# Will this change to a Trainium2 kernel pass its check?

The kernel runs 3 model parts in a row (lintf, moonenc, read2) on the 8 cores of one Trainium2 chip. It is written with Tile and Bass and kept as a source tree under src/, which a build step joins into one file. The check builds it, runs it in the instruction-level simulator with the race detector on, and compares the outputs with a reference. The source before the change passes.

## The change

~~~diff
--- a/src/lintf/merge.py
+++ b/src/lintf/merge.py
@@ -14,9 +14,10 @@
         mm.chain(pe, banks.bank(K.pairs, n)[:96, :], [(K.c.ident1[:], L.xo[:, 512 * n : 512 * n + 512])], stop=False)
 def columns(K):
     pe, act, c = K.pe, K.act, K.c
+    pe.wait_ge(K.vec, 2)
     for n in ("l.b_mup", "m.g_a0", "m.g_m0", "m.g_a1", "m.g_m1"):
         pe.wait_ge(K.ring[N[n] % RING], 16 * (N[n] // RING + 1))
-    up, gains = banks.half(K.pairs, 2)[:, :8], banks.half(K.pairs, 3)[: MC.KP, :16]
+    up, gains = banks.half(K.pairs, 6)[:, :8], banks.half(K.pairs, 7)[: MC.KP, :16]
     vectors.turn(pe, c, up, C.VEC_UP, 1, 512, 4)
     vectors.turn(pe, c, gains, MC.VEC, 4, MC.D, MC.KB).then_inc(K.vec, 1)
     act.wait_ge(K.vec, 3)
--- a/src/lintf/mix.py
+++ b/src/lintf/mix.py
@@ -1,17 +1,18 @@
 from src.common import banks, exchange, mm
 from src.common.names import AF, OP, P
 from src.lintf.project import DONE, V
-PE = {"scores": (1, 5), "k": (3, 7), "states": (4, 9), "out": (8, 10), "turned": (11, 12)}
+PE = {"k": (1, 6), "scores": (2, 7), "states": (4, 9), "out": (5, 10), "turned": (11, 12)}
 AC = {"k": (1, 4), "states": (3, 6), "turned": (7, 8)}
 TURNED_K = (range(3), range(3, 5))
 SLOTS = (range(3), range(3, 5))
-SCORES, OUT, TURNED = ((4, 6), (4, 5)), (2, 6), (3, 7)
+KTURN, SCORES, OUT, TURNED = (2, 0), ((3, 0), (4, 5)), (2, 6), (3, 7)
 def turned_k(K, g):
     pe, act, L, M = K.pe, K.act, K.l, K.lm
     tiles = TURNED_K[g]
-    out = banks.half(K.pairs, 0)
-    pe.wait_ge(M.dv1, DONE[g]["k"])
-    pe.wait_ge(*((M.ac2, AC["k"][0]) if g else (M.ac1, 18)))
+    out = banks.half(K.pairs, KTURN[g])
+    pe.wait_ge(M.dv1, DONE[1]["k"] if g else 27)
+    if g:
+        pe.wait_ge(M.dv2, 2)
     mm.turn(pe, K.c.ident, [(out[:, n * P : (n + 1) * P], L.kT[:, c * P : (c + 1) * P]) for n, c in enumerate(tiles)]).then_inc(M.pe2, 1)
     act.wait_ge(M.pe2, PE["k"][g])
     dst = L.ktok[:, tiles[0] : tiles[-1] + 1, :].rearrange("p c e -> p (c e)")
@@ -19,7 +20,8 @@
 def scores(K, g):
     pe, L, M = K.pe, K.l, K.lm
     pe.wait_ge(M.dv1, DONE[g]["q"])
-    pe.wait_ge(*((M.dv2, 2) if g else (M.ac1, V[0])))
+    if g == 0:
+        pe.wait_ge(M.ac1, 16)
     for i in range(3):
         tok = slice((3 * g + i) * P, (3 * g + i + 1) * P)
         for h in range(2):
@@ -40,8 +42,7 @@
     act.wait_ge(K.made, 11)
     pe.wait_ge(M.ac2, AC["k"][g])
     pe.wait_ge(M.ac1, V[g])
-    if g:
-        pe.wait_ge(M.ac2, AC["states"][0])
+    pe.wait_ge(*((M.ac2, AC["states"][0]) if g else (M.ac1, 18)))
     acc = banks.bank(K.pairs, 1)
     for s in slots:
         out = acc[:, (s - slots[0]) * 130 : (s - slots[0] + 1) * 130]
@@ -56,8 +57,6 @@
     pe, L, M = K.pe, K.l, K.lm
     pe.wait_ge(M.dv2, 2 * g + 2)
     pe.wait_ge(M.ac1, V[g])
-    if g == 0:
-        pe.wait_ge(K.vec, 5)
     for i in range(3 * g, 3 * g + 3):
         tok = slice(i * P, (i + 1) * P)
         out = banks.bank(K.pairs, OUT[g])[:, (i % 3) * 130 : (i % 3 + 1) * 130]
--- a/src/lintf/program.py
+++ b/src/lintf/program.py
@@ -16,46 +16,46 @@
     norm1.rows(K)
     norm1.turns(K, 0)
     norm1.columns(K)
-    spin(7, 3)
     norm1.turns(K, 1)
-    spin(7, 1)
+    merge.columns(K)
     norm1.turns(K, 2)
-    spin(7, 2)
+    spin(4, 2)
     norm1.out(K, 0, K.act, range(8))
     project.sums(K, 0, "kqv")
     project.elu_act(K, 0)
     project.elu_dve(K, 0, "k")
     for i in range(3, 6):
         norm1.turns(K, i)
-    spin(7, 2)
+    spin(7, 3)
     norm1.out(K, 1, K.dve, range(4, 8))
     norm1.out(K, 1, K.act, range(4))
     project.v_out(K, 0)
     project.elu_dve(K, 0, "q")
-    project.sums(K, 1, "kq")
-    mix.scores(K, 0)
+    def between():
+        mix.turned_k(K, 0)
+        mix.scores(K, 0)
+    project.sums(K, 1, "kq", between)
     for h in range(2):
         mix.masked(K, 0, h)
-    mix.turned_k(K, 0)
+    mix.states(K, 0)
     project.elu_act(K, 1)
     project.sums(K, 1, "v")
-    mix.states(K, 0)
     project.v_out(K, 1)
-    project.elu_dve(K, 1, "k")
-    project.elu_dve(K, 1, "q")
-    merge.columns(K)
+    mix.outputs(K, 0)
+    for s in "kq":
+        project.elu_dve(K, 1, s)
+    mix.turned_k(K, 1)
     mix.scores(K, 1)
     for h in range(2):
         mix.masked(K, 1, h)
-    mix.turned_k(K, 1)
-    mix.outputs(K, 0)
     mix.states(K, 1)
     mix.divided(K, 0)
-    spin(3, 1)
+    spin(7, 1)
     mix.outputs(K, 1)
     mix.divided(K, 1)
     mix.turned(K, 0)
     merge.residual(K)
+    spin(5, 2)
     mix.turned(K, 1)
     mix.send(K)
 def run(K):
--- a/src/lintf/project.py
+++ b/src/lintf/project.py
@@ -16,12 +16,12 @@
     ones = K.c.ones[row, :].unsqueeze(1).to_broadcast([1, 3, P])
     acc = {s: banks.bank(K.pairs, BANKS[g][s])[:, : C.HALF] for s in names}
     if g == 0:
-        pe.wait_ge(K.vec, 2)
+        pe.wait_ge(K.vec, 5)
         for s in names:
             for n in ("b_" + s, "w" + s):
                 pe.wait_ge(K.ring[N["l." + n] % RING], 16 * (N["l." + n] // RING + 1))
     else:
-        pe.wait_ge(M.dv2 if "v" in names else M.dv1, 2 if "v" in names else DONE[0]["k"])
+        pe.wait_ge(M.ac1 if "v" in names else M.dv1, V[0] if "v" in names else DONE[0]["k"])
     for s in names:
         bias = K.c.rows[row, BIAS[s] : BIAS[s] + P]
         out = acc[s].rearrange("p (i t) -> p i t", i=3)
--- a/src/order.py
+++ b/src/order.py
@@ -1,7 +1,10 @@
+EARLY = ("l.g_a", "l.b_a", "l.g_m", "l.b_m", "l.b_mup", "m.g_a0", "m.g_m0", "m.g_a1", "m.g_m1")
+FIRST = (
+    "l.x0", "l.x1", "l.x2", "l.x3", "l.b_k", "l.b_q", "l.b_v", "l.wk", "l.wq", "l.x4", "l.wv", "l.x5",
+    "l.b_o", "l.wo0", "l.wo1", "l.wu0", "l.wu1", "l.wd", "l.b_mdown", "m.b_dn",
+)
 OWN = ("l.xo", "m.cos", "m.sin")
 REST = (
-    "l.x0", "l.x1", "l.x2", "l.g_a", "l.b_a", "l.g_m", "l.b_m", "l.b_k", "l.b_q", "l.b_v", "l.wk", "l.wq", "l.x3", "l.wv", "l.x4", "l.x5",
-    "l.b_mup", "m.g_a0", "m.g_m0", "m.g_a1", "m.g_m1", "l.b_o", "l.b_mdown", "m.b_dn", "l.wo0", "l.wo1", "l.wu0", "l.wu1", "l.wd",
     ("lm", "land_mix", 16), ("lm", "out_mix", 16), "m.up0", "m.b_up0",
     ("lm", "land_h3", 16), ("lm", "out_h", 64), "r.tab0", "m.wq0", "m.wk0", "m.wv0",
     ("lm", "land_p3", 16), ("lm", "out_p", 64), "m.wo0", "r.tab1",
@@ -10,6 +13,5 @@
     ("mm", "land_qkv1", 16), ("mm", "out_qkv1", 32), "m.dn1", "r.g_m", "r.g_out", "r.tab3",
     ("mm", "land_mix1", 16), ("mm", "out_mix1", 16), "r.tab4", "r.gate", "r.up", "r.tab5", "r.wd",
 )
-_NAMES = [x for x in REST if isinstance(x, str)]
-N = {name: n for n, name in enumerate(_NAMES[:16] + list(OWN) + _NAMES[16:])}
+N = {name: n for n, name in enumerate(EARLY + FIRST + OWN + tuple(x for x in REST if isinstance(x, str)))}
 
--- a/src/schedule.py
+++ b/src/schedule.py
@@ -28,11 +28,12 @@
     K.ins = {n: {k[len(n) + 1 :]: v for k, v in ins.items() if k.startswith(n + "_")} for n in ("lintf", "moonenc", "read2")}
     return K
 def weights(K):
-    pid = K.act.partition_id()
-    own = lintf_loads.own(K.l, K.ins["lintf"], pid) | moonenc_loads.own(K.c, K.ins["moonenc"], pid)
-    stream.run(K.act, K, order.OWN, order.N, own)
     loads = lintf_loads.loads(K.l, K.c, K.ins["lintf"]) | moonenc_loads.loads(K.m, K.c, K.ins["moonenc"]) | read2_loads.loads(K.r, K.ins["read2"])
-    stream.run(K.sp, K, order.REST, order.N, loads)
+    stream.run(K.act, K, order.EARLY, order.N, loads)
+    stream.run(K.sp, K, order.FIRST, order.N, loads)
+    pid = K.sp.partition_id()
+    loads |= lintf_loads.own(K.l, K.ins["lintf"], pid) | moonenc_loads.own(K.c, K.ins["moonenc"], pid)
+    stream.run(K.sp, K, order.OWN + order.REST, order.N, loads)
 def spread_results(K, y0, y1):
     K.pool.wait_ge(K.rm.land_h2, 16)
     exchange.gather(K.pool, y0[:, :, :], K.l.y[:], K.rm.land_y0, K.rm.sent, "R p f -> S R p f")
~~~

## Review

The diff moves PE counts, banks and waits in src/lintf/mix.py, and drops the K.vec wait in outputs. This look starts from that hunk: which bank does each stage write, which count does each wait name, and who reads the banks KTURN, SCORES and OUT afterwards?

~~~text
$ cat -n src/lintf/mix.py | sed -n '1,80p'
1	from src.common import banks, exchange, mm
2	from src.common.names import AF, OP, P
3	from src.lintf.project import DONE, V
4	PE = {"scores": (1, 5), "k": (3, 7), "states": (4, 9), "out": (8, 10), "turned": (11, 12)}
5	AC = {"k": (1, 4), "states": (3, 6), "turned": (7, 8)}
6	TURNED_K = (range(3), range(3, 5))
7	SLOTS = (range(3), range(3, 5))
8	SCORES, OUT, TURNED = ((4, 6), (4, 5)), (2, 6), (3, 7)
9	def turned_k(K, g):
10	    pe, act, L, M = K.pe, K.act, K.l, K.lm
11	    tiles = TURNED_K[g]
12	    out = banks.half(K.pairs, 0)
13	    pe.wait_ge(M.dv1, DONE[g]["k"])
14	    pe.wait_ge(*((M.ac2, AC["k"][0]) if g else (M.ac1, 18)))
15	    mm.turn(pe, K.c.ident, [(out[:, n * P : (n + 1) * P], L.kT[:, c * P : (c + 1) * P]) for n, c in enumerate(tiles)]).then_inc(M.pe2, 1)
16	    act.wait_ge(M.pe2, PE["k"][g])
17	    dst = L.ktok[:, tiles[0] : tiles[-1] + 1, :].rearrange("p c e -> p (c e)")
18	    act.activation(dst, out[:, : len(tiles) * P], AF.Copy).then_inc(M.ac2, 1)
19	def scores(K, g):
20	    pe, L, M = K.pe, K.l, K.lm
21	    pe.wait_ge(M.dv1, DONE[g]["q"])
22	    pe.wait_ge(*((M.dv2, 2) if g else (M.ac1, V[0])))
23	    for i in range(3):
24	        tok = slice((3 * g + i) * P, (3 * g + i + 1) * P)
25	        for h in range(2):
26	            rows = slice(64 * h, 64 * h + 64)
27	            out = banks.bank(K.pairs, SCORES[g][h])[:, i * P : (i + 1) * P]
28	            m = pe.matmul(out, L.kT[rows, tok], L.qT[rows, tok], start=True, stop=True, skip_group_check=True)
29	            if i == 2:
30	                m.then_inc(M.pe2, 1)
31	def masked(K, g, h):
32	    dve, L, M = K.dve, K.l, K.lm
33	    dve.wait_ge(M.pe2, PE["scores"][g] + h)
34	    src = banks.bank(K.pairs, SCORES[g][h])[:, : 3 * P].rearrange("p (i t) -> p i t", t=P)
35	    mask = K.c.mask[:].unsqueeze(1).to_broadcast([P, 3, P])
36	    dve.tensor_tensor(L.A[:, h, 3 * g : 3 * g + 3, :], src, mask, OP.mult).then_inc(M.dv2, 1)
37	def states(K, g):
38	    pe, act, L, M = K.pe, K.act, K.l, K.lm
39	    slots = SLOTS[g]
40	    act.wait_ge(K.made, 11)
41	    pe.wait_ge(M.ac2, AC["k"][g])
42	    pe.wait_ge(M.ac1, V[g])
43	    if g:
44	        pe.wait_ge(M.ac2, AC["states"][0])
45	    acc = banks.bank(K.pairs, 1)
46	    for s in slots:
47	        out = acc[:, (s - slots[0]) * 130 : (s - slots[0] + 1) * 130]
48	        last = mm.chain(pe, out, [(L.ktok[:, c, :], L.va[:, c].rearrange("p h e -> p (h e)")) for c in range(s + 1)])
49	    last.then_inc(M.pe2, 1)
50	    act.wait_ge(M.pe2, PE["states"][g])
51	    src = acc[:, : len(slots) * 130].rearrange("p (s e) -> p s e", e=130)
52	    for h in range(2):
53	        rows, cols = slice(64 * h, 64 * h + 64), slice(65 * h, 65 * h + 65)
54	        act.activation(L.state[rows, slots[0] : slots[-1] + 1, cols], src[rows, :, cols], AF.Copy).then_inc(M.ac2, 1)
55	def outputs(K, g):
56	    pe, L, M = K.pe, K.l, K.lm
57	    pe.wait_ge(M.dv2, 2 * g + 2)
58	    pe.wait_ge(M.ac1, V[g])
59	    if g == 0:
60	        pe.wait_ge(K.vec, 5)
61	    for i in range(3 * g, 3 * g + 3):
62	        tok = slice(i * P, (i + 1) * P)
63	        out = banks.bank(K.pairs, OUT[g])[:, (i % 3) * 130 : (i % 3 + 1) * 130]
64	        for h in range(2):
65	            last = mm.chain(pe, out[:, 65 * h : 65 * h + 65], [(L.A[:, h, i, :], L.va[:, i, h, :])], start=h == 0, stop=i == 0)
66	        if i in (1, 4):
67	            pe.wait_ge(M.ac2, AC["states"][g])
68	        if i:
69	            last = mm.chain(pe, out, [(L.qT[:, tok], L.state[:, i - 1, :])], start=False)
70	    last.then_inc(M.pe2, 1)
71	def divided(K, g):
72	    dve, L, M = K.dve, K.l, K.lm
73	    dve.wait_ge(M.pe2, PE["out"][g])
74	    tiles = slice(3 * g, 3 * g + 3)
75	    out = banks.bank(K.pairs, OUT[g])[:, :390].rearrange("p (i h e) -> p i h e", i=3, h=2)
76	    den = L.den[:, tiles, :]
77	    dve.tensor_scalar(den, out[:, :, :, 64], 1e-6, None, OP.add).then_inc(M.dv2, 1)
78	    dve.wait_ge(M.dv2, 3 * g + 5)
79	    dve.reciprocal(den, den).then_inc(M.dv2, 1)
80	    dve.wait_ge(M.dv2, 3 * g + 6)
~~~

src/lintf/mix.py lines 9-70 show the banks, counts and the waits on M.dv1, M.ac1 and M.dv2, but not who raises M.dv1 and M.ac1. The diff edits src/lintf/project.py and mix.py line 3 imports DONE and V from it. Which instructions there raise M.ac1 to 16, 18 and V, and M.dv1 to 27 and DONE, and in which banks?

~~~text
$ cat -n src/lintf/project.py | sed -n '1,80p'
1	from src.common import banks
2	from src.common.names import AF, OP, P
3	from src.common.stream import RING
4	from src.lintf import config as C
5	from src.order import N
6	BANKS = ({"q": 4, "k": 5, "v": 6}, {"q": 7, "k": 5, "v": 6})
7	SUMS = ({"k": 4, "q": 5, "v": 6}, {"k": 10, "q": 11, "v": 12})
8	RELU = ({"k": 11, "q": 12}, {"k": 20, "q": 21})
9	DONE = ({"k": 25, "q": 30}, {"k": 31, "q": 32})
10	V = (19, 24)
11	BIAS = {"q": 0, "k": P, "v": 2 * P}
12	ORDER = (range(8), (4, 0, 5, 1, 6, 2, 7, 3))
13	def sums(K, g, names, meanwhile=None):
14	    pe, L, M = K.pe, K.l, K.lm
15	    row = slice(C.ROW_QK, C.ROW_QK + 1)
16	    ones = K.c.ones[row, :].unsqueeze(1).to_broadcast([1, 3, P])
17	    acc = {s: banks.bank(K.pairs, BANKS[g][s])[:, : C.HALF] for s in names}
18	    if g == 0:
19	        pe.wait_ge(K.vec, 2)
20	        for s in names:
21	            for n in ("b_" + s, "w" + s):
22	                pe.wait_ge(K.ring[N["l." + n] % RING], 16 * (N["l." + n] // RING + 1))
23	    else:
24	        pe.wait_ge(M.dv2 if "v" in names else M.dv1, 2 if "v" in names else DONE[0]["k"])
25	    for s in names:
26	        bias = K.c.rows[row, BIAS[s] : BIAS[s] + P]
27	        out = acc[s].rearrange("p (i t) -> p i t", i=3)
28	        left, right = (K.c.ones[row, :], bias.unsqueeze(1).to_broadcast([1, 3, P])) if s == "v" else (bias, ones)
29	        pe.matmul(out, left, right, start=True, stop=False, skip_group_check=True)
30	    for n, j in enumerate(ORDER[g]):
31	        if n == 4 and meanwhile:
32	            meanwhile()
33	        if g == 0:
34	            pe.wait_ge(M.ac1, 3 + j)
35	        elif "k" in names:
36	            pe.wait_ge(M.ac1 if j < 4 else M.dv1, 15 + j if j < 4 else 22 + j)
37	        stop = n == 7
38	        for s in names:
39	            w = {"q": L.wq, "k": L.wk, "v": L.wv}[s][:, j, :]
40	            if s != "v":
41	                last = pe.matmul(acc[s], w, L.hT[:, j, g * C.HALF : (g + 1) * C.HALF], start=False, stop=stop, skip_group_check=True)
42	            else:
43	                for i in range(3):
44	                    tokens = L.hT[:, j, g * C.HALF + i * P : g * C.HALF + (i + 1) * P]
45	                    last = pe.matmul(acc[s][:, i * P : (i + 1) * P], tokens, w, start=False, stop=stop, skip_group_check=True)
46	            if stop:
47	                last.then_inc(M.pe1, 1)
48	def elu_act(K, g):
49	    act, L, M = K.act, K.l, K.lm
50	    for s in "kq":
51	        act.wait_ge(M.pe1, SUMS[g][s])
52	        if g == 1:
53	            act.wait_ge(M.dv1, DONE[0][s])
54	        src = banks.bank(K.pairs, BANKS[g][s])[:, : C.HALF]
55	        act.activation(L.e[:, "qk".index(s), :], src, AF.Relu, scale=-1.0).then_inc(M.ac1, 1)
56	    for s in "kq":
57	        e = L.e[:, "qk".index(s), :]
58	        act.wait_ge(M.ac1, RELU[g][s])
59	        act.activation(e, e, AF.Exp, scale=-1.0).then_inc(M.ac1, 1)
60	def elu_dve(K, g, s):
61	    dve, L, M = K.dve, K.l, K.lm
62	    out = (L.qT if s == "q" else L.kT)[:, g * C.HALF : (g + 1) * C.HALF]
63	    src = banks.bank(K.pairs, BANKS[g][s])[:, : C.HALF]
64	    dve.wait_ge(M.ac1, RELU[g][s] + 2)
65	    dve.scalar_tensor_tensor(out, src, 1.0, L.e[:, "qk".index(s), :], OP.add, OP.max).then_inc(M.dv1, 1)
66	def v_out(K, g):
67	    act, L, M = K.act, K.l, K.lm
68	    act.wait_ge(M.pe1, SUMS[g]["v"])
69	    act.wait_ge(K.made, 11)
70	    src = banks.bank(K.pairs, BANKS[g]["v"])[:, : C.HALF].rearrange("p (i h e) -> p i h e", i=3, h=2)
71	    act.activation(L.va[:, 3 * g : 3 * g + 3, :, 0:64], src, AF.Copy).then_inc(M.ac1, 1)
~~~

project.py lines 35-71 raise M.ac1 in elu_act and v_out and M.dv1 in elu_dve; counts 16, 18 and 27 come from elsewhere. mix.py lines 12 and 27 and project.py line 17 go through banks.half and banks.bank. Where do K.vec, K.ring, RING, spin, half, bank and each other M.ac1 or M.dv1 increment stand in the tree?

~~~text
$ grep -rnE 'K\.vec|K\.ring|RING|def spin|def half|def bank|then_inc\(M\.(ac1|dv1|pe1)|def run\(|def turn\(' src
src/schedule.py:23:    K.pairs, K.ring, K.c = banks.place(nc), stream.ring(tc), Consts(nc)
src/schedule.py:24:    K.made, K.vec, K.end, K.end2, K.gone, K.gone2 = (tc.alloc_semaphore(n) for n in ("made", "vec", "end", "end2", "gone", "gone2"))
src/schedule.py:54:def run(tc, ins, outs):
src/common/mm.py:6:def turn(pe, ident, pairs):
src/common/warm.py:2:def spin(pe, ident, bank, count):
src/common/banks.py:4:def bank(pairs, k):
src/common/banks.py:6:def half(pairs, k):
src/common/stream.py:1:RING = 16
src/common/stream.py:3:    return [tc.alloc_semaphore(f"load{k}") for k in range(RING)]
src/common/stream.py:4:def run(queue, K, names, numbers, loads):
src/common/stream.py:11:        if n >= RING:
src/common/stream.py:12:            queue.wait_ge(K.ring[n % RING], 16 * (n // RING))
src/common/stream.py:13:        queue.dma_start(*loads[name]).then_inc(K.ring[n % RING], 16)
src/common/vectors.py:2:def turn(pe, c, psum, at, n, width, blocks):
src/moonenc/mlp.py:3:from src.common.stream import RING
src/moonenc/mlp.py:9:    K.pe.wait_ge(K.ring[n % RING], 16 * (n // RING + 1))
src/moonenc/project.py:3:from src.common.stream import RING
src/moonenc/project.py:10:        pool.wait_ge(K.ring[N["m." + n] % RING], 16 * (N["m." + n] // RING + 1))
src/moonenc/project.py:23:        pe.wait_ge(K.ring[load % RING], 16 * (load // RING + 1))
src/moonenc/attend.py:80:def run(K, l):
src/moonenc/attend.py:81:    def spin(count):
src/moonenc/program.py:13:def run(K):
src/moonenc/program.py:15:    def spin(bank, count):
src/read2/readout.py:98:def run(K):
src/read2/mlp.py:3:from src.common.stream import RING
src/read2/mlp.py:8:    engine.wait_ge(K.ring[n % RING], 16 * (n // RING + 1))
src/read2/fill.py:3:from src.common.stream import RING
src/read2/fill.py:22:        pe.wait_ge(K.ring[load % RING], 16 * (load // RING + 1))
src/read2/program.py:5:    def spin(count):
src/lintf/norm1.py:3:from src.common.stream import RING
src/lintf/norm1.py:9:        pe.wait_ge(K.ring[N["l." + n] % RING], 16 * (N["l." + n] // RING + 1))
src/lintf/norm1.py:11:    vectors.turn(pe, c, psum, C.VEC, 4, C.D, 8).then_inc(K.vec, 1)
src/lintf/norm1.py:12:    act.wait_ge(K.vec, 1)
src/lintf/norm1.py:13:    vectors.out(act, c.cols[:, :32], psum, 4, 8).then_inc(K.vec, 1)
src/lintf/norm1.py:16:    dve.wait_ge(K.ring[n % RING], 16 * (n // RING + 1))
src/lintf/norm1.py:17:    norm.moments(dve, L.st[:, i % 2], L.x[:, i, :], C.D).then_inc(M.dv1, 1)
src/lintf/norm1.py:24:        dve.bn_aggr(mv, L.st[:, i % 2]).then_inc(M.dv1, 1)
src/lintf/norm1.py:26:        dve.tensor_scalar(var, var, C.EPS, None, OP.add).then_inc(M.dv1, 1)
src/lintf/norm1.py:33:            norm.minus(dve, L.nmr[:, i : i + 1], mean, rstd).then_inc(M.dv1, 1)
src/lintf/norm1.py:35:            norm.center_act(act, L.xh[:, i, :], L.x[:, i, :], L.nmr[:, i : i + 1], rstd).then_inc(M.ac1, 1)
(69 lines in all)
~~~

The grep shows stream.py lines 11-13 with a ring of 16 and norm1.py lines 11-35 raising K.vec, M.dv1 and M.ac1; its list stopped at 40 of 69 lines, so it is incomplete. From src/lintf/norm1.py: which banks do columns and turns write, which engine reads them, and at which M.ac1 and M.dv1 counts are they freed?

~~~text
$ cat -n src/lintf/norm1.py | sed -n '1,70p'
1	from src.common import banks, mm, norm, vectors
2	from src.common.names import AF, OP
3	from src.common.stream import RING
4	from src.lintf import config as C
5	from src.order import N
6	def columns(K):
7	    pe, act, c = K.pe, K.act, K.c
8	    for n in ("g_a", "b_a", "g_m", "b_m"):
9	        pe.wait_ge(K.ring[N["l." + n] % RING], 16 * (N["l." + n] // RING + 1))
10	    psum = banks.half(K.pairs, 5)
11	    vectors.turn(pe, c, psum, C.VEC, 4, C.D, 8).then_inc(K.vec, 1)
12	    act.wait_ge(K.vec, 1)
13	    vectors.out(act, c.cols[:, :32], psum, 4, 8).then_inc(K.vec, 1)
14	def stats(K, i):
15	    dve, L, M, n = K.dve, K.l, K.lm, N[f"l.x{i}"]
16	    dve.wait_ge(K.ring[n % RING], 16 * (n // RING + 1))
17	    norm.moments(dve, L.st[:, i % 2], L.x[:, i, :], C.D).then_inc(M.dv1, 1)
18	def rows(K):
19	    dve, pool, act, L, M = K.dve, K.pool, K.act, K.l, K.lm
20	    stats(K, 0)
21	    for i in range(C.TILES):
22	        mv, mean, var, rstd = L.mv[:, i], L.mv[:, i, 0:1], L.mv[:, i, 1:2], L.rstd[:, i : i + 1]
23	        dve.wait_ge(M.dv1, max(4 * i, 1))
24	        dve.bn_aggr(mv, L.st[:, i % 2]).then_inc(M.dv1, 1)
25	        dve.wait_ge(M.dv1, 4 * i + 2)
26	        dve.tensor_scalar(var, var, C.EPS, None, OP.add).then_inc(M.dv1, 1)
27	        pool.wait_ge(M.dv1, 4 * i + 3)
28	        norm.inverse(pool, rstd, var, K.c.half[:]).then_inc(M.po1, 1)
29	        if i < 5:
30	            stats(K, i + 1)
31	        dve.wait_ge(M.po1, i + 1)
32	        if i < 2:
33	            norm.minus(dve, L.nmr[:, i : i + 1], mean, rstd).then_inc(M.dv1, 1)
34	            act.wait_ge(M.dv1, 4 * i + 5)
35	            norm.center_act(act, L.xh[:, i, :], L.x[:, i, :], L.nmr[:, i : i + 1], rstd).then_inc(M.ac1, 1)
36	        else:
37	            if i > 2:
38	                dve.wait_ge(M.pe1, i - 2)
39	            norm.center(dve, L.xh[:, i % 3, :], L.x[:, i, :], mean, rstd).then_inc(M.dv1, 1)
40	def turns(K, i):
41	    pe, L, M = K.pe, K.l, K.lm
42	    pe.wait_ge(M.ac1 if i < 2 else M.dv1, i + 1 if i < 2 else min(4 * i + 5, 24))
43	    x = L.xh[:, i % 3, :].rearrange("p (c j) -> p j c", j=8)
44	    for b in range(4):
45	        if i == 3:
46	            pe.wait_ge(M.ac1, 2 * b + 4)
47	        out = banks.half(K.pairs, b)[:, :768].rearrange("p (j i c) -> p j i c", j=2, i=3)
48	        last = mm.turn(pe, K.c.ident, [(out[:, j, i % 3, :], x[:, 2 * b + j, :]) for j in range(2)])
49	    last.then_inc(M.pe1, 1)
50	def out(K, g, engine, blocks):
51	    c, L, M = K.c.cols, K.l, K.lm
52	    engine.wait_ge(K.vec, 2)
53	    engine.wait_ge(M.pe1, 3 if g == 0 else 9)
54	    for j in blocks:
55	        src = banks.half(K.pairs, j // 2)[:, (j % 2) * C.HALF : (j % 2 + 1) * C.HALF]
56	        dst, gain, bias = L.hT[:, j, g * C.HALF : (g + 1) * C.HALF], c[:, C.G_A[j] : C.G_A[j] + 1], c[:, C.B_A[j] : C.B_A[j] + 1]
57	        if engine is K.act:
58	            engine.activation(dst, src, AF.Identity, scale=gain, bias=bias).then_inc(M.ac1, 1)
59	        else:
60	            engine.tensor_scalar(dst, src, gain, bias, OP.mult, OP.add).then_inc(M.dv1, 1)
~~~

norm1.py lines 44-60, with the norm1.out calls for group 1 in the diff, put halves 0-3 under act for blocks 0-3 and dve for 4-7, on M.ac1 15-18 and M.dv1 26-29. Open hazards: banks 0, 2, 3 reused early; halves 6, 7 of columns; dropped K.vec wait; pe2 order; ring on two queues. From the diff's src/lintf/merge.py: who writes and reads the column results and residual banks?

~~~text
$ cat -n src/lintf/merge.py | sed -n '1,65p'
1	from src.common import banks, exchange, mm, norm, vectors
2	from src.common.names import AF, OP
3	from src.common.stream import RING
4	from src.lintf import config as C
5	from src.lintf import mix
6	from src.moonenc import config as MC
7	from src.order import N
8	def residual(K):
9	    pe, L = K.pe, K.l
10	    pe.wait_ge(K.lm.ac2, mix.AC["states"][1])
11	    for n in ("xo", "b_o"):
12	        pe.wait_ge(K.ring[N["l." + n] % RING], 16 * (N["l." + n] // RING + 1))
13	    for n in range(2):
14	        mm.chain(pe, banks.bank(K.pairs, n)[:96, :], [(K.c.ident1[:], L.xo[:, 512 * n : 512 * n + 512])], stop=False)
15	def columns(K):
16	    pe, act, c = K.pe, K.act, K.c
17	    for n in ("l.b_mup", "m.g_a0", "m.g_m0", "m.g_a1", "m.g_m1"):
18	        pe.wait_ge(K.ring[N[n] % RING], 16 * (N[n] // RING + 1))
19	    up, gains = banks.half(K.pairs, 2)[:, :8], banks.half(K.pairs, 3)[: MC.KP, :16]
20	    vectors.turn(pe, c, up, C.VEC_UP, 1, 512, 4)
21	    vectors.turn(pe, c, gains, MC.VEC, 4, MC.D, MC.KB).then_inc(K.vec, 1)
22	    act.wait_ge(K.vec, 3)
23	    vectors.out(act, c.cols[:, C.B_UP : C.B_UP + 4], up, 1, 4).then_inc(K.vec, 1)
24	    vectors.out(act, c.cols[: MC.KP, MC.GAIN : MC.GAIN + 16], gains, 4, MC.KB).then_inc(K.vec, 1)
25	def sums(K):
26	    pe, L, M = K.pe, K.l, K.lm
27	    pe.wait_ge(M.land_mix, 16)
28	    for n in ("wo0", "wo1"):
29	        pe.wait_ge(K.ring[N["l." + n] % RING], 16 * (N["l." + n] // RING + 1))
30	    for n in range(2):
31	        at = slice(512 * n, 512 * n + 512)
32	        mm.chain(pe, banks.bank(K.pairs, n)[:96, :], [(L.mixA[:, r, :], L.wo[:, r, at]) for r in range(8)], start=False).then_inc(M.pe3, 1)
33	def normed(K):
34	    dve, act, pool, L, M = K.dve, K.act, K.pool, K.l, K.lm
35	    half = [banks.bank(K.pairs, n)[:96, :] for n in range(2)]
36	    st, mv, rstd, nmr = L.st[:96, 0], L.mv[:96, 0], L.rstd[:96, 0:1], L.nmr[:96, 0:1]
37	    for n in range(2):
38	        dve.wait_ge(M.pe3, 1 + n)
39	        last = norm.moments(dve, st[:, n : n + 1], half[n], 512)
40	    last.then_inc(M.dv3, 1)
41	    dve.wait_ge(M.dv3, 1)
42	    dve.bn_aggr(mv, st).then_inc(M.dv3, 1)
43	    dve.wait_ge(M.dv3, 2)
44	    dve.tensor_scalar(mv[:, 1:2], mv[:, 1:2], C.EPS, None, OP.add).then_inc(M.dv3, 1)
45	    pool.wait_ge(M.dv3, 3)
46	    norm.inverse(pool, rstd, mv[:, 1:2], K.c.half[:96]).then_inc(M.po3, 1)
47	    dve.wait_ge(M.po3, 1)
48	    norm.minus(dve, nmr, mv[:, 0:1], rstd).then_inc(M.dv3, 1)
49	    norm.center(dve, L.xh2[:, :512], half[0], mv[:, 0:1], rstd).then_inc(M.dv3, 1)
50	    act.wait_ge(M.dv3, 4)
51	    norm.center_act(act, L.xh2[:, 512:], half[1], nmr, rstd).then_inc(M.ac3, 1)
52	def turned(K):
53	    pe, act, dve, L, M, c = K.pe, K.act, K.dve, K.l, K.lm, K.c.cols
54	    pe.wait_ge(M.dv3, 5)
55	    pe.wait_ge(M.ac3, 1)
56	    x = L.xh2[:].rearrange("p (c j) -> p j c", j=8)
57	    for n, blocks in enumerate((range(5), range(5, 8))):
58	        out = banks.half(K.pairs, 2 + n)
59	        mm.turn(pe, K.c.ident, [(out[:, (j % 5) * 96 : (j % 5 + 1) * 96], x[:, j, :]) for j in blocks]).then_inc(M.pe3, 1)
60	    dve.wait_ge(M.pe3, 3)
61	    act.wait_ge(M.pe3, 4)
62	    for j in range(8):
63	        src = banks.half(K.pairs, 2 + j // 5)[:, (j % 5) * 96 : (j % 5 + 1) * 96].rearrange("p (i r) -> p i r", r=16)
64	        gain, bias = c[:, C.G_M[j] : C.G_M[j] + 1], c[:, C.B_M[j] : C.B_M[j] + 1]
65	        if j < 5:
~~~

merge.py lines 10-24 answer: residual uses banks 0 and 1 after M.ac2 6, and act writes the column results to c.cols at C.B_UP and MC.GAIN. That write now lands before norm1.py lines 56-60 read G_A and B_A. Do those column ranges, or the input ranges VEC, VEC_UP and MC.VEC, overlap?

~~~text
$ grep -rnE '\b(G_A|B_A|G_M|B_M|B_UP|GAIN|GAINS|VEC|VEC_UP|KB|KP|HALF|ROW_QK|ROW_\w+) *(,|=)|\(.*VEC.*\) *=|cols *=|self\.(vec|cols|rows|ones|ident)|c\.cols\b' src
src/common/consts.py:7:        self.ident = z.put("ident", [P, P], BF)
src/common/consts.py:8:        self.ident1 = z.put("ident1", [97, 96], BF)
src/common/consts.py:11:        self.ones = z.put("ones", [P, P], BF)
src/common/consts.py:13:        self.vec = z.put("vec", [P, 1024], BF)
src/common/consts.py:14:        self.cols = z.put("cols", [P, 64], F32)
src/common/consts.py:15:        self.rows = z.put("rows", [P, 1024], BF)
src/common/consts.py:19:        pool.memset(self.ones[:], 1.0)
src/common/consts.py:21:        pool.memset(self.ident[:], 0.0).then_inc(made, 1)
src/common/consts.py:23:        pool.affine_select(out=self.ident[:], in_=self.ident[:], compare_op=OP.not_equal, fill=1.0, base=0, pattern=[[-1, P]], channel_multiplier=1).then_inc(made, 1)
src/common/consts.py:28:        pool.tensor_copy(self.ident1[:96], self.ident[:96, :96]).then_inc(made, 1)
src/common/consts.py:30:        pool.memset(self.ident1[96:97], 1.0).then_inc(made, 1)
src/common/consts.py:35:            nc.vector.tensor_reduce(self.pick[:, 80 : 80 + ROWS], self.ident[:].rearrange("p (s r) -> p r s", r=ROWS), AX.X, OP.add).then_inc(made, 1)
src/moonenc/config.py:2:KB, KP, HB = 4, 104, 13
src/moonenc/config.py:7:GAIN, VEC = 32, 32
src/moonenc/mlp.py:17:        mm.turn(pe, K.c.ident, [(out[: C.KP, b * C.OWN : (b + 1) * C.OWN], x[:, 2 * n + b, :]) for b in range(2)]).then_inc(T.peC, 1)
src/moonenc/mlp.py:19:        src, dst = banks.half(K.pairs, 6 * n)[: C.KP, : 2 * C.OWN], M.mT[:, 2 * n : 2 * n + 2, :].rearrange("p b t -> p (b t)")
src/moonenc/plan.py:3:from src.moonenc.config import D, HB, HID, KB, KP, OWN
src/moonenc/plan.py:7:        self.w = {n: z.put("w" + n, [KP, KB, D], BF) for n in "qkvo"}
src/moonenc/plan.py:8:        self.up = z.put("up", [KP + 1, KB, HID], BF)
src/moonenc/plan.py:17:        self.hT = z.put("hT", [KP, KB, OWN], BF)
src/moonenc/plan.py:18:        self.hM = z.put("hM", [KP + 1, KB, OWN], BF)
src/moonenc/plan.py:27:        self.mT = z.put("mT", [KP, KB, OWN], BF)
src/moonenc/normed.py:34:        pairs = [(bank[: C.KP, b * C.OWN : (b + 1) * C.OWN], x[:, 2 * n + b, :]) for b in range(2)]
src/moonenc/normed.py:40:            src, dst = bank[: C.KP, b * C.OWN : (b + 1) * C.OWN], out[: C.KP, 2 * n + b, :]
src/moonenc/normed.py:42:            g = K.c.cols[: C.KP, at : at + 1]
src/read2/config.py:2:KB, KP = 6, 96
src/read2/config.py:4:HALF = 288
src/read2/readout.py:121:        at = slice(n * C.HALF, (n + 1) * C.HALF)
src/read2/mlp.py:40:    turned = [banks.half(K.pairs, n)[: C.KP, :384] for n in range(2)]
src/read2/mlp.py:63:    out = banks.half(K.pairs, 3)[: C.KP, :256]
src/read2/mlp.py:72:        at = slice(n * C.HALF, (n + 1) * C.HALF)
src/read2/mlp.py:99:        at = slice(n * C.HALF, (n + 1) * C.HALF)
src/read2/plan.py:3:from src.read2.config import D, GROUPS, HID, KB, KP, OWN, TILES
src/read2/plan.py:8:        self.gu = z.put("gu", [KP, KB, 2 * HID], BF)
src/read2/plan.py:9:        self.wd = z.put("wd", [KP, 2, D], BF)
src/read2/plan.py:27:        self.hT = z.put("hT", [KP, KB, P], BF)
src/read2/plan.py:30:        self.hidT = z.put("hidT", [KP, 2, P], BF)
src/read2/combine.py:32:        at = slice(n * C.HALF, (n + 1) * C.HALF)
src/lintf/norm1.py:11:    vectors.turn(pe, c, psum, C.VEC, 4, C.D, 8).then_inc(K.vec, 1)
src/lintf/norm1.py:13:    vectors.out(act, c.cols[:, :32], psum, 4, 8).then_inc(K.vec, 1)
(63 lines in all)
~~~

The lines gave moonenc/config.py line 7 (GAIN 32, VEC 32) and consts.py lines 13-14 (vec of P rows, cols of 64), but not the lintf ranges, which stay open. schedule.py line 23 and the grep named src/common's banks, warm, vectors and stream: how are half, bank, spin, turn and out laid on the banks, and what do they wait for?

~~~text
$ grep -rnE 'psum|pairs|pe\.|bank|queue|wait_ge|activation|AF\.' src/common
src/common/mm.py:1:def chain(pe, out, pairs, start=True, stop=True):
src/common/mm.py:2:    pairs = list(pairs)
src/common/mm.py:3:    for n, (lhsT, rhs) in enumerate(pairs):
src/common/mm.py:4:        last = pe.matmul(out, lhsT, rhs, start=start and n == 0, stop=stop and n == len(pairs) - 1, skip_group_check=True)
src/common/mm.py:6:def turn(pe, ident, pairs):
src/common/mm.py:7:    for out, src in pairs:
src/common/mm.py:9:        last = pe.transpose(out, src, ident[:rows, :rows])
src/common/norm.py:13:    return act.activation(out, x, AF.Identity, bias=nmr, scale=rstd)
src/common/warm.py:2:def spin(pe, ident, bank, count):
src/common/warm.py:3:    out = bank.rearrange("p (n c) -> p n c", c=P)
src/common/warm.py:6:        pe.matmul(out, ident[:], rhs, start=True, stop=True)
src/common/banks.py:3:    return [nc.alloc_psum_tensor(f"pair{k}", [P, 2, 512], F32) for k in range(4)]
src/common/banks.py:4:def bank(pairs, k):
src/common/banks.py:5:    return pairs[k // 2][:, k % 2, :]
src/common/banks.py:6:def half(pairs, k):
src/common/banks.py:7:    return pairs[k // 2][:, k % 2, :].bitcast(BF)
src/common/stream.py:4:def run(queue, K, names, numbers, loads):
src/common/stream.py:8:            queue.wait_ge(getattr(getattr(K, marks), semaphore), count)
src/common/stream.py:12:            queue.wait_ge(K.ring[n % RING], 16 * (n // RING))
src/common/stream.py:13:        queue.dma_start(*loads[name]).then_inc(K.ring[n % RING], 16)
src/common/consts.py:22:        pool.wait_ge(made, 2)
src/common/consts.py:25:        pool.wait_ge(made, 4)
src/common/consts.py:29:        pool.wait_ge(made, 7)
src/common/consts.py:31:        pool.wait_ge(made, 8)
src/common/consts.py:33:        nc.vector.wait_ge(made, 8)
src/common/vectors.py:2:def turn(pe, c, psum, at, n, width, blocks):
src/common/vectors.py:6:        out = psum[: width // blocks, j * step : j * step + n]
src/common/vectors.py:7:        last = pe.transpose(out, src[:, j, :], c.ident[at : at + n, at : at + n])
src/common/vectors.py:9:def out(act, cols, psum, n, blocks):
src/common/vectors.py:11:    src = psum[:, : blocks * step].rearrange("p (j v) -> p j v", v=step)[:, :, :n]
src/common/vectors.py:12:    return act.activation(cols.rearrange("p (j v) -> p j v", v=n), src, AF.Copy)
src/common/softmax.py:5:    return act.activation(out, scores, AF.Exp, bias=minus, scale=scale, accum_out=total)
~~~

The ranges of src/lintf/config.py, imported as C by norm1.py line 4, are still unread, and merge.py line 23 writes c.cols at C.B_UP. What are VEC, VEC_UP, B_UP, G_A, B_A, G_M and B_M there, and do they clear the 32 to 48 of moonenc/config.py line 7?

~~~text
$ grep -rnE . src/lintf/config.py
1:D, TILES, KB, EPS = 1024, 6, 8, 1e-5
2:HALF = 384
3:OWN = 96
4:PIECES = ((0, 1), (1, 1), (2, 2), (4, 2))
5:SENDS = ((0, 2), (2, 2), (4, 1), (5, 1))
6:NEXT, LATE_N = 416, 304
7:LATE = ((5, "act"), (7, "act"), (6, "act"), (5, "act"), (7, "dve"), (6, "act"), (5, "dve"), (7, "dve"), (4, "act"), (5, "dve"), (7, "act"), (6, "act"))
8:LATE_WINDOWS = (range(0, 3), range(3, 7), range(7, 10), range(10, 12))
9:G_A, B_A, G_M, B_M = ([4 * j + v for j in range(8)] for v in range(4))
10:B_UP = 48
11:VEC, VEC_UP = 0, 64
12:ROW_O, ROW_D, ROW_QK = 0, 32, 96
~~~

config.py lines 9-11 give B_UP 48, VEC 0 and VEC_UP 64, so the 32-48 gains overlap no lintf column; src/common shows eight banks and spin filling a whole one. Open: spin's argument order, what runs before norm1.rows and after send. From src/lintf/program.py: what surrounds the moved calls, and in which order do the engines enter?

~~~text
$ cat -n src/lintf/program.py | sed -n '1,80p'
1	from src.common import banks, exchange, warm
2	from src.common.names import AF
3	from src.lintf import merge, mix, mlp, norm1, project
4	from src.moonenc import program as moonenc
5	from src.moonenc.project import tables
6	from src.read2 import fill
7	from src.read2.config import WINDOWS
8	def start(K):
9	    K.c.make(K.pool, K.made)
10	    K.pool.memset(K.l.va[:], 1.0).then_inc(K.made, 1)
11	    K.pool.memset(K.l.state[:], 0.0).then_inc(K.made, 1)
12	    exchange.credit(K.pool, K.lm.ready, K.lm.out_ready)
13	    K.c.picker(K.nc, K.made)
14	    K.pe.wait_ge(K.made, 3)
15	def heads(K, spin):
16	    norm1.rows(K)
17	    norm1.turns(K, 0)
18	    norm1.columns(K)
19	    spin(7, 3)
20	    norm1.turns(K, 1)
21	    spin(7, 1)
22	    norm1.turns(K, 2)
23	    spin(7, 2)
24	    norm1.out(K, 0, K.act, range(8))
25	    project.sums(K, 0, "kqv")
26	    project.elu_act(K, 0)
27	    project.elu_dve(K, 0, "k")
28	    for i in range(3, 6):
29	        norm1.turns(K, i)
30	    spin(7, 2)
31	    norm1.out(K, 1, K.dve, range(4, 8))
32	    norm1.out(K, 1, K.act, range(4))
33	    project.v_out(K, 0)
34	    project.elu_dve(K, 0, "q")
35	    project.sums(K, 1, "kq")
36	    mix.scores(K, 0)
37	    for h in range(2):
38	        mix.masked(K, 0, h)
39	    mix.turned_k(K, 0)
40	    project.elu_act(K, 1)
41	    project.sums(K, 1, "v")
42	    mix.states(K, 0)
43	    project.v_out(K, 1)
44	    project.elu_dve(K, 1, "k")
45	    project.elu_dve(K, 1, "q")
46	    merge.columns(K)
47	    mix.scores(K, 1)
48	    for h in range(2):
49	        mix.masked(K, 1, h)
50	    mix.turned_k(K, 1)
51	    mix.outputs(K, 0)
52	    mix.states(K, 1)
53	    mix.divided(K, 0)
54	    spin(3, 1)
55	    mix.outputs(K, 1)
56	    mix.divided(K, 1)
57	    mix.turned(K, 0)
58	    merge.residual(K)
59	    mix.turned(K, 1)
60	    mix.send(K)
61	def run(K):
62	    def spin(bank, count):
63	        warm.spin(K.pe, K.c.ident, banks.bank(K.pairs, bank), count)
64	    start(K)
65	    spin(4, 15)
66	    heads(K, spin)
67	    spin(5, 12)
68	    merge.sums(K)
69	    spin(5, 10)
70	    merge.normed(K)
71	    merge.turned(K)
72	    merge.spread(K)
73	    tables(K)
74	    moonenc.prepare(K)
75	    K.act.preload_act_table(AF.Gelu_apprx_tanh)
76	    spin(4, 15)
77	    mlp.up(K, 0)
78	    mlp.up(K, 1)
79	    for i in (0, 1):
80	        mlp.down(K, i)
~~~

program.py lines 62-63 settle spin's order as bank, then count, and line 14 has PE wait for K.made 3. After send, merge.sums (line 68) and merge.turned (line 71) write banks 0 to 3 again. ktok, A and state, written in mix.py lines 18, 36 and 54, now move earlier for group 0: do L's tiles in src/lintf/plan.py share bytes with x, xh, hT or e?

~~~text
$ grep -rnE . src/lintf/plan.py
1:from src.common.arena import Zone
2:from src.common.names import BF, F32, P
3:class Plan:
4:    def __init__(self, nc):
5:        def zone(name):
6:            return Zone(nc, name, "l")
7:        self.x = zone("x").put("x", [P, 6, 1024], BF)
8:        self.xh = zone("hid").put("xh", [P, 3, 1024], BF)
9:        self.hT = zone("norm").put("hT", [P, 8, 768], BF)
10:        z = zone("qkv")
11:        self.wq, self.wk, self.wv = (z.put(n, [P, 8, P], BF) for n in ("wq", "wk", "wv"))
12:        self.wo = zone("wo").put("wo", [P, 8, 1024], BF)
13:        z = zone("mlp")
14:        self.wd = z.put("wd", [P, 4, 1024], BF)
15:        self.wu = z.put("wu", [P, 8, 512], BF)
16:        self.h2A = zone("x").put("h2A", [P, 6144], BF)
17:        self.got = zone("norm").put("got", [P, 6, 1024], BF)
18:        self.hid = zone("hid").put("hid", [P, 4, 768], BF)
19:        self.part = zone("wo").put("part", [P, 6, 1024], BF)
20:        z = zone("keep")
21:        self.qT = z.put("qT", [P, 768], BF)
22:        self.kT = z.put("kT", [P, 768], BF)
23:        self.e = z.put("e", [P, 2, 384], F32)
24:        self.xh2 = z.put("xh2", [96, 1024], BF, at=3072)
25:        z.at = 6144
26:        self.ktok = z.put("ktok", [P, 5, P], BF)
27:        self.va = z.put("va", [P, 6, 2, 65], BF)
28:        self.A = z.put("A", [P, 2, 6, P], BF)
29:        self.state = z.put("state", [P, 5, 130], BF)
30:        self.mix = z.put("mix", [P, 6, P], BF)
31:        self.mixT = z.put("mixT", [P, 8, 6, 16], BF)
32:        self.mixA = z.put("mixA", [P, 8, 96], BF)
33:        self.xo = z.put("xo", [97, 1024], BF)
34:        self.h2 = z.put("h2", [P, 6, 8, 16], BF)
35:        z.at = 21696
36:        self.x2 = z.put("x2", [96, 1024], F32)
37:        self.y = z.put("y", [96, 1024], BF)
38:        self.st = z.put("st", [P, 2, 2, 6], F32)
39:        self.mv = z.put("mv", [P, 6, 2], F32)
40:        self.rstd = z.put("rstd", [P, 6], F32)
(50 lines in all)
~~~

plan.py lines 20-34 place qT to h2 one after another in zone keep, with xh2 on the first two thirds of e, from 3072, as the one overlap, so ktok, A and state share no byte with x, xh, hT or e. Open: load numbers and destinations under order.N. Where are the renumbered vectors, xo, cos, sin and biases loaded and awaited, and who calls partition_id?

~~~text
$ grep -rnE '"(l\.|m\.)?(cos|sin|xo|b_o|b_dn|b_mdown|b_mup|b_up|g_a|b_a|g_m|b_m|g_a0|g_m1)"|\b(vec|rows|xo|cos|sin)\[|partition_id|wait_ge\(K\.vec|weights\(K|[^_]N\[' src
src/schedule.py:30:def weights(K):
src/schedule.py:31:    pid = K.act.partition_id()
src/schedule.py:61:        weights(K)
src/common/vectors.py:3:    src = c.vec[at : at + n, :width].rearrange("v (p j) -> v j p", j=blocks)
src/order.py:1:OWN = ("l.xo", "m.cos", "m.sin")
src/order.py:3:    "l.x0", "l.x1", "l.x2", "l.g_a", "l.b_a", "l.g_m", "l.b_m", "l.b_k", "l.b_q", "l.b_v", "l.wk", "l.wq", "l.x3", "l.wv", "l.x4", "l.x5",
src/order.py:4:    "l.b_mup", "m.g_a0", "m.g_m0", "m.g_a1", "m.g_m1", "l.b_o", "l.b_mdown", "m.b_dn", "l.wo0", "l.wo1", "l.wu0", "l.wu1", "l.wd",
src/moonenc/mlp.py:8:    n = N["m." + name]
src/moonenc/mlp.py:63:    wait_load(K, "b_dn")
src/moonenc/mlp.py:64:    mm.chain(pe, acc, [(K.c.ones[row, : C.OWN], K.c.rows[row, l * C.D : (l + 1) * C.D])], stop=False)
src/moonenc/project.py:9:    for n in ("cos", "sin"):
src/moonenc/project.py:10:        pool.wait_ge(K.ring[N["m." + n] % RING], 16 * (N["m." + n] // RING + 1))
src/moonenc/project.py:22:        load = N[f"m.w{name}{l}"]
src/moonenc/loads.py:5:    for n, name in enumerate(("cos", "sin")):
src/moonenc/loads.py:11:    out = {"m.b_dn": (c.rows[C.ROW : C.ROW + 1, : 2 * C.D], ins["b_down"][:, :].rearrange("l c -> (l c)")[None, :])}
src/moonenc/loads.py:13:        for k, n in enumerate(("g_a", "g_m")):
src/moonenc/loads.py:15:            out[f"m.{n}{l}"] = c.vec[row : row + 1, : C.D], ins[n][l : l + 1, :]
src/moonenc/loads.py:19:        out[f"m.b_up{l}"] = M.up[C.KP : C.KP + 1, 3, :], ins["b_up"][l : l + 1, :]
src/moonenc/attend.py:34:def weights(K, l, i):
src/moonenc/attend.py:89:        weights(K, l, i)
src/read2/readout.py:41:def weights(K, g):
src/read2/readout.py:103:    weights(K, 0)
src/read2/readout.py:111:            weights(K, g + 1)
src/read2/mlp.py:7:    n = N["r." + name]
src/read2/mlp.py:25:    wait_load(K, dve, "g_m")
src/read2/fill.py:21:        load = N[f"r.tab{g}"]
src/read2/loads.py:11:    for n, name in enumerate(("g_m", "g_out")):
src/lintf/norm1.py:8:    for n in ("g_a", "b_a", "g_m", "b_m"):
src/lintf/norm1.py:9:        pe.wait_ge(K.ring[N["l." + n] % RING], 16 * (N["l." + n] // RING + 1))
src/lintf/norm1.py:12:    act.wait_ge(K.vec, 1)
src/lintf/norm1.py:15:    dve, L, M, n = K.dve, K.l, K.lm, N[f"l.x{i}"]
src/lintf/norm1.py:52:    engine.wait_ge(K.vec, 2)
src/lintf/mix.py:60:        pe.wait_ge(K.vec, 5)
src/lintf/mlp.py:11:        for load in (N["l.wu0"], N["l.wu1"]):
src/lintf/mlp.py:22:            last = mm.chain(pe, out, [(L.wu[:, j, :].rearrange("p (c m) -> p m c", m=4)[:, m, :], rows[:, j]) for j in range(8)])
src/lintf/mlp.py:24:        act.wait_ge(K.vec, 5)
src/lintf/mlp.py:33:        pe.wait_ge(K.ring[N["l.wd"] % RING], 16 * (N["l.wd"] // RING + 1))
src/lintf/mlp.py:39:    acc = banks.bank(K.pairs, DOWN[i % 3])[:, : C.NEXT]
src/lintf/mlp.py:56:    pe.wait_ge(K.ring[N["l.b_mdown"] % RING], 16 * (N["l.b_mdown"] // RING + 1))
src/lintf/mlp.py:60:    mm.chain(pe, banks.bank(K.pairs, 2)[:96, : C.NEXT], [(c.ones[row, :96], c.rows[row, : C.NEXT])], stop=False)
(57 lines in all)
~~~

The list (cut at 40 of 57) has cos and sin awaited by N in moonenc/project.py lines 9-10, b_dn, b_mdown and wd by N, and mlp.py line 24 waiting for K.vec 5; schedule.py line 31 is the partition_id call in src. Open: mix.turned's banks 3 and 7. Which counts do divided and turned in src/lintf/mix.py wait for before turned writes them?

~~~text
$ cat -n src/lintf/mix.py | sed -n '76,120p'
76	    den = L.den[:, tiles, :]
77	    dve.tensor_scalar(den, out[:, :, :, 64], 1e-6, None, OP.add).then_inc(M.dv2, 1)
78	    dve.wait_ge(M.dv2, 3 * g + 5)
79	    dve.reciprocal(den, den).then_inc(M.dv2, 1)
80	    dve.wait_ge(M.dv2, 3 * g + 6)
81	    mix = L.mix[:, tiles, :].rearrange("p i (h e) -> p i h e", h=2)
82	    dve.tensor_tensor(mix, out[:, :, :, 0:64], den.unsqueeze(3).to_broadcast([P, 3, 2, 64]), OP.mult).then_inc(M.dv2, 1)
83	def turned(K, g):
84	    pe, act, L, M = K.pe, K.act, K.l, K.lm
85	    pe.wait_ge(M.dv2, 3 * g + 7)
86	    out = banks.half(K.pairs, TURNED[g])
87	    mm.turn(pe, K.c.ident, [(out[:, n * P : (n + 1) * P], L.mix[:, 3 * g + n, :]) for n in range(3)]).then_inc(M.pe2, 1)
88	    act.wait_ge(M.pe2, PE["turned"][g])
89	    dst = L.mixT[:, :, 3 * g : 3 * g + 3, :].rearrange("p s i r -> p i s r")
90	    act.activation(dst, out[:, : 3 * P].rearrange("p (i s r) -> p i s r", i=3, r=16), AF.Copy).then_inc(M.ac2, 1)
91	def send(K):
92	    pool, L, M = K.pool, K.l, K.lm
93	    pool.wait_ge(M.ready, 16)
94	    pool.wait_ge(M.ac2, AC["turned"][1])
95	    exchange.scatter(pool, L.mixA[:], L.mixT[:].rearrange("p s i r -> p s (i r)"), M.land_mix, M.out_mix, "R p S f -> S p R f")
~~~

mix.py lines 78-86 show divided meeting M.dv2 5 and 8, and turned waiting for 7 or 10 before it writes banks 3 and 7, after the masked and elu reads. Left open: partition_id's acceptance on sp, whose body was not read, and stream.py lines 4-10, seen in part. Does the check bear out that the waits read close the moved hazards?

## Verdict

1. The change moves columns to halves 6/7, turned_k(0) to bank 2, scores(0) to banks 3/0, reorders PE work and redivides the loads between act and sp.
2. Columns: PE now waits K.vec 2 before raising 3; act raises 4 and 5 (merge.py 21-24); sums(0) waits 5 before banks 6 and 7 are reused, replacing the wait in outputs. config.py 9-11 and moonenc/config.py 7 keep columns 0-31, 32-47 and 48-51 apart.
3. Weightiest risk, norm1's halves: dve blocks 4-7 raise M.dv1 26-29, act blocks 0-3 raise M.ac1 15-18 (norm1.py 54-60). turned_k(0) waits 27 for bank 2; scores(0) waits M.dv1 30 and M.ac1 16 for banks 3 and 0; states(0) waits M.ac1 18 for bank 1. All cover.
4. Later reuse: bank 2 by M.ac2 1 in states(0); bank 0 by M.dv2 2; bank 6 by V[0], then V[1]; banks 4, 5 and 7 by M.dv1 32, bank 5's spin by M.dv2 4.
5. M.pe2 runs k 1, scores 2-3, states 4, out 5, k 6, scores 7-8, states 9, out 10, turned 11-12, matching PE. Inside sums, M.dv1 30 needs no later PE work, so no cycle.
6. Ring: act holds numbers 0-8; sp waits for each slot's previous load (stream.py 11-13). Numbers from 32 stay.
7. plan.py 20-34 keeps ktok, A and state apart. partition_id on sp stays unread, likely harmless.

Forecast: passes.

## The check

~~~text
tile_stack_lintf_moonenc_read2.py: 41 modules, 1766 lines
Relative error of output 0 in the simulator: 3.095e-03
Relative error of output 1 in the simulator: 3.554e-03
Relative error of output 2 in the simulator: 9.596e-03
1 passed
~~~

## What the pass rests on

The check passed, so the waits held, yet does not say which mattered most. sums(0) waiting for K.vec 5 stands, in the lines read, between act's reads of half 6 and PE's first v bias write. How does the race detector in lib/concourse decide order: by waits met, or by simulated time?

~~~text
$ grep -rnE 'RaceCondition|race_detect|happens.before|vector.clock' lib/concourse
(library or docs, not printed)
~~~

The grep lists race_detector.pyi lines 41-44, with RaceCondition, SemaphoreRace and PsumBankConflict, but those lines do not show whether order is by waits or by time. Does the kernel fail once sums(0) waits for K.vec 2, which merge.columns already met on PE, in place of 5?

In src/lintf/project.py, sums(0) waits for K.vec 5, raised by act after vectors.out has read halves 6 and 7. With 2, which PE met at merge.columns, the v bias matmul of sums(0) overwrites bank 6 before the first M.ac1 wait of its loop. turns(2), between merge.columns and sums(0), waits for M.dv1, and spin waits for nothing. The race detector should report PE's write against act's read.

~~~diff
--- a/src/lintf/project.py
+++ b/src/lintf/project.py
@@ -16,7 +16,7 @@
     ones = K.c.ones[row, :].unsqueeze(1).to_broadcast([1, 3, P])
     acc = {s: banks.bank(K.pairs, BANKS[g][s])[:, : C.HALF] for s in names}
     if g == 0:
-        pe.wait_ge(K.vec, 5)
+        pe.wait_ge(K.vec, 2)
         for s in names:
             for n in ("b_" + s, "w" + s):
                 pe.wait_ge(K.ring[N["l." + n] % RING], 16 * (N["l." + n] // RING + 1))
~~~

The build succeeds and the run likely ends in a RaceCondition on the PSUM of pair3, bank 6, between act's activation in vectors.out and PE's v bias matmul in project.sums.

~~~text
tile_stack_lintf_moonenc_read2.py: 41 modules, 1766 lines
E   concourse.bass_interp.WorkerRaceCondition: Worker process crashed during simulation: 1 (exit code 1), 2 (exit code 1), 3 (exit code 1), 4 (exit code 1), 5 (exit code 1), 6 (exit code 1), 7 (exit code 1), 8 (exit code 1)
E   Worker 1 raised bass_rust.PsumBankConflict: PSUM bank conflict (core 0): PE WRITE(pair3) and the earlier PE WRITE(pair3) both use PSUM bank 6, partitions 0-31, and nothing orders them: the earlier instruction is PE instruction #43 and engine PE is only synchronized with PE instructions through #31. PSUM collision: two Tensor Engine matmuls from different row tiles (stationary operands at SBUF partitions 64 and 96, tiling mode 32x128) write the same PSUM bank quadrant (partitions 0-127 and 0-127) without ordering. The PE array runs different row tiles of one tiling mode concurrently; on trn2 this is NRT error 1004 (PSUM_COLLISION) at 4 or more fp32 columns per matmul and silently wrong sums at 1-2 columns. Order the two with a semaphore wait, or put them on different banks. (neuron-cc's scheduler fences such pairs, in a pass concourse does not run; Tile serializes the accesses to each PSUM bank.)
E   Prior Instruction I-478 :  PE Matmult out=[dt.bfloat16@pair3_set+6:[[2048, 128], [1, 1]]] in=[dt.bfloat16@timed_kernel/c_ident_94_set+8256:[[128, 1], [1, 1]], dt.bfloat16@timed_kernel/c_vec_100_set+65539:[[1024, 1], [4, 128]]] start_tensor_calc=True stop_tensor_calc=True is_transpose=True tile_size=(32, 128) tile_position=(64, 0)  layer=timed_kernel
E   Current Instruction I-516 :  PE Matmult out=[dt.float32@pair3_set:[[1024, 128], [1, 384]]] in=[dt.bfloat16@timed_kernel/c_rows_102_set+98560:[[1024, 1], [0, 3], [1, 128]], dt.bfloat16@timed_kernel/c_ones_98_set+12288:[[128, 1], [1, 128]]] start_tensor_calc=True stop_tensor_calc=False tile_size=(32, 128) tile_position=(96, 0)  layer=timed_kernel
E   Prior WRITE AP: PhysicalAccessPattern(ap=[[2048, 128], [1, 1]], offset=7, dtype=dt.bfloat16, dynamic_ap_info=None, memref='pair3', memsetref='pair3_set', shape_register=None, bass_ap=None)
E   Current WRITE AP: PhysicalAccessPattern(ap=[[1024, 128], [1, 384]], offset=0, dtype=dt.float32, dynamic_ap_info=None, memref='pair3', memsetref='pair3_set', shape_register=None, bass_ap=None)
E   Prior Instruction Traceback:
E     File "test_sim_stack_lintf_moonenc_read2.py", line 1161, in test_tile_stack_lintf_moonenc_read2
E       _rtest()
E     File "test_sim_stack_lintf_moonenc_read2.py", line 867, in test_tile_stack_lintf_moonenc_read2
E       _ret = tile_stack_lintf_moonenc_read2_kernel(tc, ins, outs)
E     File "src/main.py:12, in tile_stack_lintf_moonenc_read2_kernel
E       schedule__run(tc, ins, outs)
E     File "src/schedule.py:63, in schedule__run
E       lintf_program__run(K)
E     File "src/lintf/program.py:66, in lintf_program__run
E       lintf_program__heads(K, spin)
E     File "src/lintf/program.py:20, in lintf_program__heads
E       lintf_merge__columns(K)
E     File "src/lintf/merge.py:21, in lintf_merge__columns
E       common_vectors__turn(pe, c, up, lintf_config__VEC_UP, 1, 512, 4)
E     File "src/common/vectors.py:7, in common_vectors__turn
E       last = pe.transpose(out, src[:, j, :], c.ident[at : at + n, at : at + n])
E   Current Instruction Traceback:
E     File "test_sim_stack_lintf_moonenc_read2.py", line 1161, in test_tile_stack_lintf_moonenc_read2
E       _rtest()
E     File "test_sim_stack_lintf_moonenc_read2.py", line 867, in test_tile_stack_lintf_moonenc_read2
E       _ret = tile_stack_lintf_moonenc_read2_kernel(tc, ins, outs)
E     File "src/main.py:12, in tile_stack_lintf_moonenc_read2_kernel
E       schedule__run(tc, ins, outs)
E     File "src/schedule.py:63, in schedule__run
E       lintf_program__run(K)
E     File "src/lintf/program.py:66, in lintf_program__run
E       lintf_program__heads(K, spin)
E     File "src/lintf/program.py:24, in lintf_program__heads
E       lintf_project__sums(K, 0, "kqv")
E     File "src/lintf/project.py:29, in lintf_project__sums
E       pe.matmul(out, left, right, start=True, stop=False, skip_group_check=True)
E   (The other workers' errors are in this exception's `raised`, and on stderr.)
1 failed
~~~

## Why

In the changed kernel, `merge.columns` has PE transpose `VEC_UP` into half 6 and the gains into half 7, raising `K.vec` to 3; act waits for 3, reads both halves and raises 4 and 5. `sums(0)` waits for 5 before its v bias matmul writes bank 6, and the check passed. With 2 there, worker 1 raised `PsumBankConflict`: a `VEC_UP` transpose and that matmul, from row tiles 64 and 96, wrote bank 6 unordered. The runs do not isolate the other moved waits, banks or load queues, nor whether 3 would do.

The try's forecast slipped in naming act's read: the reported pair is two PE writes, which their place on one engine had not ordered.

In both passing versions PE waited for `K.vec` 5 before overwriting the half that held the `VEC_UP` transposes; with 2 in `sums(0)`, the changed kernel failed.

Read before the verdict: src/lintf/mix.py:1-80, src/lintf/project.py:1-80, src/lintf/norm1.py:1-70, src/lintf/merge.py:1-65, src/lintf/program.py:1-80, src/lintf/mix.py:76-120.
